# Will this change to a Trainium2 kernel pass its check?

The kernel runs 3 model parts in a row (unet, mamba780, pythia1b) on the 8 cores of one Trainium2 chip. It is written with Tile and Bass and kept as a source tree under src/, which a build step joins into one file. The check builds it, runs it in the instruction-level simulator with the race detector on, and compares the outputs with a reference. The source before the change passes.

## The change

~~~diff
--- a/src/common/groupnorm.py
+++ b/src/common/groupnorm.py
@@ -1,4 +1,5 @@
 from src.common import pe as pe_warm
+from src.common import rms
 from src.common.kit import ALU
 def moments(kit, n, i, rows):
     v, s = kit.nc.vector, kit.s
@@ -23,7 +24,7 @@
     v.wait_ge(s.dve, n.dve + 2)
     v.tensor_scalar(gs[:, 3:4], gs[:, 2:3], 0.0, eps, ALU.max, ALU.add).then_inc(s.dve)
     nc.gpsimd.wait_ge(s.dve, n.dve + 3)
-    nc.gpsimd.tensor_tensor(gs[:, 1:2], gs[:, 3:4], m["mhalf"][0:4], ALU.pow).then_inc(s.pool)
+    rms.inverse_root(kit, gs[:, 1:2], gs[:, 3:4], slice(0, 4)).then_inc(s.pool)
     pe_warm.warm(kit, idle, 4)
     pe.wait_ge(s.pool, n.pool + 1)
     pe.matmul(back[:, 0:2], m["back"][:, 0], gs[:, 0:2], start=True, stop=True)
--- /dev/null
+++ b/src/common/groups.py
@@ -0,0 +1,7 @@
+def group(i):
+    return slice(32 * (i % 4), 32 * (i % 4) + 32)
+def add_up(kit, out, tiles, columns):
+    for i in tiles:
+        mm = kit.nc.tensor.matmul(out[:, 32 * i : 32 * i + 32], columns(i), kit.m["sel4b"], start=True, stop=True)
+    return mm
+
--- /dev/null
+++ b/src/common/rms.py
@@ -0,0 +1,8 @@
+from src.common.kit import ALU
+def shifted(kit, out, sums, share, eps):
+    return kit.nc.vector.tensor_scalar(out, sums, share, eps, ALU.mult, ALU.add)
+def inverse_root(kit, out, value, rows=slice(0, 128)):
+    half = kit.m["mhalf"][rows]
+    half = half.to_broadcast([half.shape[0], value.shape[1]]) if value.shape[1] > 1 else half
+    return kit.nc.gpsimd.tensor_tensor(out, value, half, ALU.pow)
+
--- /dev/null
+++ b/src/common/softmax.py
@@ -0,0 +1,6 @@
+from src.common.kit import ACT, ALU, AX
+def negative_max(kit, out, scores):
+    return kit.nc.vector.tensor_reduce(out, scores, AX.X, ALU.max, negate=True)
+def exps(kit, out, scores, shift, total, scale=1.0):
+    return kit.nc.scalar.activation(out, scores, ACT.Exp, bias=shift, scale=scale, accum_out=total)
+
--- /dev/null
+++ b/src/mamba/decay.py
@@ -0,0 +1,28 @@
+from src.common.kit import ACT, ALU
+def products(kit, banks, b):
+    nc, m = kit.nc, kit.m
+    for i, bank in enumerate(banks):
+        for h in range(3):
+            ps = kit.ps[bank][:, 128 * h : 128 * h + 128]
+            for half in range(2):
+                col = 6 * b + 3 * i + h
+                nc.tensor.matmul(ps, m["dAb"][:, half, col : col + 1].to_broadcast([128, 128]), m["trib"], start=half == 0, stop=False)
+            mm = nc.tensor.matmul(ps, m["identb"], m["fence"], start=False, stop=True)
+        mm.then_inc(kit.s.pe)
+def exps(kit, n, b, groups, banks):
+    a, m, s = kit.nc.scalar, kit.m, kit.s
+    for i in range(2):
+        a.wait_ge(s.pe, n.pe + groups[i])
+        for h in range(3):
+            bias = m["nlr"][:, b, 3 * i + h : 3 * i + h + 1]
+            a.activation(m["fd"][:, 3 * i + h], kit.ps[banks[i]][:, 128 * h : 128 * h + 128], ACT.Exp, bias=bias).then_inc(s.act)
+def links(kit, b, slot, act):
+    v, m, s = kit.nc.vector, kit.m, kit.s
+    for h in range(6):
+        v.wait_ge(s.act, act + 1 + h)
+        v.tensor_tensor(m["lk"][:, slot, h], m["fd"][:, h], m["gT"][:, b], ALU.mult).then_inc(s.dve)
+def skip(kit, b, cols, head, count):
+    m, f = kit.m, kit.m["skp"][:, head : head + count].unsqueeze(2).to_broadcast([128, count, 64])
+    heads = lambda ap: ap.rearrange("p (h e) -> p h e", h=count)
+    kit.nc.gpsimd.tensor_tensor(heads(m["vs"][:, b, cols]), heads(m["vT"][:, b, cols]), f, ALU.mult).then_inc(kit.s.pool)
+
--- a/src/mamba/out.py
+++ b/src/mamba/out.py
@@ -1,4 +1,4 @@
-from src.common import exchange
+from src.common import exchange, rms
 from src.common.kit import ALU, AX
 from src.common.arena import F32
 from src.mamba.config import COLS, EPS, WO
@@ -13,9 +13,9 @@
     sums = Y[:, :, 384:386].bitcast(F32).rearrange("p r one -> p (r one)")
     v.tensor_reduce(r[:, 0:1], sums, AX.X, ALU.add).then_inc(s.dve)
     v.wait_ge(s.dve, n.dve + 1)
-    v.tensor_scalar(r[:, 0:1], r[:, 0:1], 1.0 / 3072.0, EPS, ALU.mult, ALU.add).then_inc(s.dve)
+    rms.shifted(kit, r[:, 0:1], r[:, 0:1], 1.0 / 3072.0, EPS).then_inc(s.dve)
     g.wait_ge(s.dve, n.dve + 2)
-    g.tensor_tensor(r[:, 1:2], r[:, 0:1], m["mhalf"], ALU.pow).then_inc(s.pool)
+    rms.inverse_root(kit, r[:, 1:2], r[:, 0:1]).then_inc(s.pool)
     pe.wait_ge(s.recv[LANE[b]], GATHERED[b])
     pe.wait_ge(s.ring[WO % 8], 16 * (WO // 8 + 1))
     pe.wait_ge(s.dve, n.dve)
--- a/src/mamba/prenorm.py
+++ b/src/mamba/prenorm.py
@@ -1,4 +1,4 @@
-from src.common import params
+from src.common import params, rms
 from src.common.kit import ACT, ALU
 from src.mamba.config import EPS, GA, PARAM_ROWS, TP, TV
 from src.mamba.weights import PARAM_LOADS
@@ -31,10 +31,10 @@
     x = m["G0"][:, :, 0:384]
     for engine in (v, a, g):
         engine.wait_ge(s.recv[5], 48)
+    a.activation(m["sqb"][:, 5:10], x[:, 5:10], ACT.Square).then_inc(s.act)
     for i in range(2):
         a.dma_start(out=m["dup"][96 + 16 * i : 112 + 16 * i], in_=x[0:16, 8 + i]).then_inc(s.par[3], 16)
     g.tensor_copy(m["dup"][0:96], x[0:96, 1]).then_inc(s.pool)
-    a.activation(m["sqb"][:, 5:10], x[:, 5:10], ACT.Square).then_inc(s.act)
     v.tensor_tensor(m["sqb"][:, 0:5], x[:, 0:5], x[:, 0:5], ALU.mult).then_inc(s.dve)
     for t in range(12):
         if t == 11:
@@ -51,9 +51,9 @@
             mm = pe.matmul(ss[:, b : b + 1], m["sqb"][:, t, 128 * b : 128 * b + 128], m["wts"][:, t : t + 1], start=t == 0, stop=t == 9)
     mm.then_inc(s.pe)
     v.wait_ge(s.pe, n.pe + 1)
-    v.tensor_scalar(m["rst"], ss, 1.0 / 1536.0, EPS, ALU.mult, ALU.add).then_inc(s.dve)
+    rms.shifted(kit, m["rst"], ss, 1.0 / 1536.0, EPS).then_inc(s.dve)
     g.wait_ge(s.dve, n.dve + 15)
-    g.tensor_tensor(m["rst"], m["rst"], m["mhalf"].to_broadcast([128, 3]), ALU.pow).then_inc(s.pool)
+    rms.inverse_root(kit, m["rst"], m["rst"]).then_inc(s.pool)
     return n._replace(pe=n.pe + 1, act=n.act + 1, dve=n.dve + 15, pool=n.pool + 2)
 def row(kit, n):
     nc, m, s = kit.nc, kit.m, kit.s
--- a/src/mamba/proj.py
+++ b/src/mamba/proj.py
@@ -1,6 +1,6 @@
 from src.common import exchange
 from src.common.kit import ACT, ALU
-from src.mamba import prenorm
+from src.mamba import decay, prenorm
 from src.mamba.config import DT, PG, U, Z
 PE_END, ACT_END, DVE_END, POOL_END = 22, 26, 32, 3
 Z_PE, Z_ACT, Z_DVE = {2: 4, 0: 6, 1: 8}, {2: 3, 0: 5, 1: 6}, {2: 2, 0: 4, 1: 5}
@@ -30,16 +30,6 @@
     for i, b in enumerate(chunks):
         mm = nc.tensor.transpose(kit.psb(bank)[:, 128 * i : 128 * i + 128], m["uS"][:, k, 128 * b : 128 * b + 128], m["identb"])
     mm.then_inc(kit.s.pe)
-def decays(kit, banks, b):
-    nc, m = kit.nc, kit.m
-    for i, bank in enumerate(banks):
-        for h in range(3):
-            ps = kit.ps[bank][:, 128 * h : 128 * h + 128]
-            for half in range(2):
-                col = 6 * b + 3 * i + h
-                nc.tensor.matmul(ps, m["dAb"][:, half, col : col + 1].to_broadcast([128, 128]), m["trib"], start=half == 0, stop=False)
-            mm = nc.tensor.matmul(ps, m["identb"], m["fence"], start=False, stop=True)
-        mm.then_inc(kit.s.pe)
 def run_pe(kit, n, xg_at):
     nc, m, s = kit.nc, kit.m, kit.s
     pe = nc.tensor
@@ -77,7 +67,7 @@
     conv(kit, 2, 0)
     act(6)
     dve(11)
-    decays(kit, (3, 4), 2)
+    decay.products(kit, (3, 4), 2)
     tile(kit, 0, m["mu"], 256)
     dve(12)
     conv(kit, 1, 1)
@@ -123,25 +113,13 @@
     a.activation(flat("ec"), kit.ps[6][:, 32:50], ACT.Exp).then_inc(s.act)
     a.activation(flat("elr"), flat("lr"), ACT.Exp).then_inc(s.act)
     a.activation(flat("dte"), flat("dte"), ACT.Exp).then_inc(s.act)
-    fades(kit, n, 2, (15, 16), (3, 4))
+    decay.exps(kit, n, 2, (15, 16), (3, 4))
     silu_conv(14, 2, 0)
     silu_conv(18, 1, 1)
     by_position(19, 2, 0)
     silu_conv(20, 5, 2)
     by_position(21, 1, 1)
     by_position(22, 5, 2)
-def fades(kit, n, b, groups, banks):
-    a, m, s = kit.nc.scalar, kit.m, kit.s
-    for i in range(2):
-        a.wait_ge(s.pe, n.pe + groups[i])
-        for h in range(3):
-            bias = m["nlr"][:, b, 3 * i + h : 3 * i + h + 1]
-            a.activation(m["fd"][:, 3 * i + h], kit.ps[banks[i]][:, 128 * h : 128 * h + 128], ACT.Exp, bias=bias).then_inc(s.act)
-def links(kit, b, slot, act):
-    v, m, s = kit.nc.vector, kit.m, kit.s
-    for h in range(6):
-        v.wait_ge(s.act, act + 1 + h)
-        v.tensor_tensor(m["lk"][:, slot, h], m["fd"][:, h], m["gT"][:, b], ALU.mult).then_inc(s.dve)
 def run_dve(kit, n):
     nc, m, s = kit.nc, kit.m, kit.s
     v = nc.vector
@@ -184,7 +162,7 @@
     v.tensor_tensor(flat("dte"), kit.ps[6][:, 32:50], flat("lr"), ALU.subtract).then_inc(s.dve)
     act(14)
     v.tensor_tensor(m["dte"], m["dte"], m["dt"], ALU.mult).then_inc(s.dve)
-    links(kit, 2, 0, n.act + 14)
+    decay.links(kit, 2, 0, n.act + 14)
     scaled(17, 0, 2)
     v.wait_ge(s.dve, n.dve + 16)
     factors(0, 2, 19)
@@ -196,11 +174,7 @@
     exchange.grant(kit, 2, [kit.m["Z2"]])
     for k in range(3):
         kit.nc.gpsimd.wait_ge(kit.s.act, n.act + (23, 25, 26)[k])
-        skip(kit, 2, slice(128 * k, 128 * k + 128), 2 * k, 2)
-def skip(kit, b, cols, head, count):
-    m, f = kit.m, kit.m["skp"][:, head : head + count].unsqueeze(2).to_broadcast([128, count, 64])
-    heads = lambda ap: ap.rearrange("p (h e) -> p h e", h=count)
-    kit.nc.gpsimd.tensor_tensor(heads(m["vs"][:, b, cols]), heads(m["vT"][:, b, cols]), f, ALU.mult).then_inc(kit.s.pool)
+        decay.skip(kit, 2, slice(128 * k, 128 * k + 128), 2 * k, 2)
 def run(kit, n, xg_at):
     run_pe(kit, n, xg_at)
     run_act(kit, n)
--- a/src/mamba/ssd.py
+++ b/src/mamba/ssd.py
@@ -1,7 +1,7 @@
 from src.common import exchange
 from src.common.arena import F32
 from src.common.kit import ACT, ALU
-from src.mamba import proj
+from src.mamba import decay
 from src.mamba.config import ORDER
 LANE = {2: 3, 0: 4, 1: 2}
 INSIDE, BEFORE, DECAY, TURNED = (0, 5, 0), (3, None, 2), (None, (1, 2), (1, 2)), (4, 4, 0)
@@ -27,18 +27,18 @@
 def values(kit, n, b):
     g, m, s = kit.nc.gpsimd, kit.m, kit.s
     g.tensor_tensor(heads(m["vdt"][:, b]), heads(m["vT"][:, b]), wide(m["dt"][:, b]), ALU.mult).then_inc(s.pool)
-    proj.skip(kit, b, slice(0, 384), 0, 6)
+    decay.skip(kit, b, slice(0, 384), 0, 6)
     return n._replace(pool=n.pool + 2)
 def decays(kit, n, i):
     s, b = kit.s, ORDER[i]
     kit.nc.tensor.wait_ge(s.act, n.act)
     kit.nc.tensor.wait_ge(s.dve, n.dve)
-    proj.decays(kit, DECAY[i], b)
+    decay.products(kit, DECAY[i], b)
     kit.nc.scalar.wait_ge(s.dve, n.dve)
-    proj.fades(kit, n, b, (1, 2), DECAY[i])
+    decay.exps(kit, n, b, (1, 2), DECAY[i])
     return n._replace(pe=n.pe + 2, act=n.act + 6)
 def links(kit, n, i, act):
-    proj.links(kit, ORDER[i], i % 2, act - 6)
+    decay.links(kit, ORDER[i], i % 2, act - 6)
     return n._replace(dve=n.dve + 6)
 def quadratic(kit, n, i, values_at, links_at):
     nc, m, s = kit.nc, kit.m, kit.s
--- a/src/pythia/attn.py
+++ b/src/pythia/attn.py
@@ -1,4 +1,6 @@
-from src.common.kit import ACT, ALU, AX
+from src.common import groups
+from src.common import softmax as steps
+from src.common.kit import ALU
 from src.pythia.config import FIRST, QKV, V
 from src.pythia.weights import PARAM_LOADS
 def project(kit, n, ready):
@@ -10,7 +12,7 @@
     pe.wait_ge(s.par[4], 16 * PARAM_LOADS)
     for t in range(16):
         pe.wait_ge(s.dve, ready)
-        g = slice(32 * (t % 4), 32 * (t % 4) + 32)
+        g = groups.group(t)
         for ps, a, b in halves:
             pe.matmul(ps[g], m["hA"][:, t], m["pqkv"][:, t, a:b], start=t < 4, stop=t >= 12 and t % 4 != 0)
     for ps, a, b in halves:
@@ -35,9 +37,7 @@
     flat, ps = m["qkvp"].rearrange("p k e -> p (k e)"), kit.ps[4][:, 0:192]
     nc.tensor.wait_ge(s.act, act)
     nc.tensor.wait_ge(s.dve, dve)
-    for i in range(6):
-        mm = nc.tensor.matmul(ps[:, 32 * i : 32 * i + 32], flat[:, 128 * i : 128 * i + 128], m["sel4b"], start=True, stop=True)
-    mm.then_inc(s.pe)
+    groups.add_up(kit, ps, range(6), lambda i: flat[:, 128 * i : 128 * i + 128]).then_inc(s.pe)
     v.wait_ge(s.pe, n.pe + 1)
     v.tensor_copy(m["qT"], ps[:, 0:64].rearrange("p (e t) -> p e t", e=2)).then_inc(s.dve)
     v.tensor_copy(m["qkvT"].rearrange("p k t -> p (k t)"), ps).then_inc(s.dve)
@@ -73,11 +73,11 @@
     nc, m, s = kit.nc, kit.m, kit.s
     v, sx, p = nc.vector, m["sx"], m["pr"][:, 0:129]
     v.wait_ge(s.dve, n.dve)
-    v.tensor_reduce(sx[:, 0:1], m["sall"][:, 0:129], AX.X, ALU.max, negate=True).then_inc(s.dve)
+    steps.negative_max(kit, sx[:, 0:1], m["sall"][:, 0:129]).then_inc(s.dve)
     v.wait_ge(s.dve, n.dve + 1)
     v.tensor_scalar_mul(sx[:, 1:2], sx[:, 0:1], 0.0625).then_inc(s.dve)
     nc.scalar.wait_ge(s.dve, n.dve + 2)
-    nc.scalar.activation(p, m["sall"][:, 0:129], ACT.Exp, bias=sx[:, 1:2], scale=0.0625, accum_out=sx[:, 2:3]).then_inc(s.act)
+    steps.exps(kit, p, m["sall"][:, 0:129], sx[:, 1:2], sx[:, 2:3], 0.0625).then_inc(s.act)
     v.wait_ge(s.act, n.act + 1)
     v.reciprocal(sx[:, 3:4], sx[:, 2:3]).then_inc(s.dve)
     v.wait_ge(s.dve, n.dve + 3)
--- a/src/pythia/ffn.py
+++ b/src/pythia/ffn.py
@@ -1,3 +1,4 @@
+from src.common import groups
 from src.common.kit import ACT, ALU
 from src.pythia.config import BU, DOWN, FIRST, OUT, UP
 BANKS = (1, 2, 3, 7)
@@ -8,7 +9,7 @@
         pe.wait_ge(s.ring[load % 8], 16 * (load // 8 + 1))
     for t in range(16):
         pe.wait_ge(s.dve, ready)
-        g = slice(32 * (t % 4), 32 * (t % 4) + 32)
+        g = groups.group(t)
         for i in range(2):
             mm = pe.matmul(kit.ps[(3, 7)[i]][g], m["hM"][:, t], m["pup"][:, t, 512 * i : 512 * i + 512], start=t < 4, stop=t >= 12)
     mm.then_inc(s.pe)
@@ -22,9 +23,7 @@
     ps = kit.ps[1][:, 0:256]
     nc.tensor.wait_ge(s.act, act)
     nc.tensor.wait_ge(s.dve, dve)
-    for k in range(8):
-        mm = nc.tensor.matmul(ps[:, 32 * k : 32 * k + 32], m["upS"][:, 128 * k : 128 * k + 128], m["sel4b"], start=True, stop=True)
-    mm.then_inc(s.pe)
+    groups.add_up(kit, ps, range(8), lambda k: m["upS"][:, 128 * k : 128 * k + 128]).then_inc(s.pe)
     bias = m["pp"][:, BU : BU + 8].unsqueeze(2).to_broadcast([128, 8, 32])
     nc.vector.wait_ge(s.pe, n.pe + 1)
     nc.vector.tensor_tensor(m["pre"], ps.rearrange("p (k t) -> p k t", k=8), bias, ALU.add).then_inc(s.dve)
@@ -33,7 +32,7 @@
     nc.scalar.activation(m["sx"][:, 4:5], m["mhalf"][0:32], ACT.Exp).then_inc(s.act)
     return n._replace(pe=n.pe + 1, act=n.act + 2, dve=n.dve + 1)
 def product(kit, i, lhs, rhs, last):
-    g = slice(32 * (i % 4), 32 * (i % 4) + 32)
+    g = groups.group(i)
     for k, bank in enumerate(BANKS):
         mm = kit.nc.tensor.matmul(kit.ps[bank][g], lhs, rhs[:, 512 * k : 512 * k + 512], start=i < 4, stop=last)
     return mm
@@ -58,10 +57,9 @@
         engine = (nc.vector, nc.scalar)[k % 2]
         engine.wait_ge(s.pe, n.pe + 1)
         (nc.scalar.copy(out, kit.ps[bank]).then_inc(s.act) if k % 2 else nc.vector.tensor_copy(out, kit.ps[bank]).then_inc(s.dve))
-    for c in range(16):
-        if c % 4 == 0:
-            pe.wait_ge(*((s.act, n.act + c // 8 + 1) if c // 4 % 2 else (s.dve, n.dve + c // 8 + 1)))
-        mm = pe.matmul(kit.ps[4][:, 32 * c : 32 * c + 32], m["dsb"][:, 128 * c : 128 * c + 128], m["sel4b"], start=True, stop=True)
+    for k in range(4):
+        pe.wait_ge(*((s.act, n.act + k // 2 + 1) if k % 2 else (s.dve, n.dve + k // 2 + 1)))
+        mm = groups.add_up(kit, kit.ps[4], range(4 * k, 4 * k + 4), lambda c: m["dsb"][:, 128 * c : 128 * c + 128])
     mm.then_inc(s.pe)
     nc.vector.wait_ge(s.pe, n.pe + 2)
     nc.vector.tensor_copy(m["part"], kit.ps[4].rearrange("p (c t) -> p c t", c=16)[:, :, FIRST:]).then_inc(s.dve)
--- a/src/pythia/final.py
+++ b/src/pythia/final.py
@@ -14,7 +14,7 @@
     ps = kit.ps[5][:, 0:384].rearrange("p (c t) -> p c t", c=16)
     for lo, hi in ((0, 12), (12, 16)):
         pe.matmul(ps[:, lo:hi], m["identb"], m["xs"][:, lo % 12 : lo % 12 + hi - lo, FIRST:], start=lo == 0, stop=False)
-    pe_warm.warm(kit, 4, 10)
+    pe_warm.warm(kit, 4, 18)
     pe.wait_ge(s.recv[0], 128)
     for r in range(8):
         mm = pe.matmul(kit.ps[5][:, 0:384], m["identb"], m["GP"][:, r], start=False, stop=r == 7)
--- a/src/pythia/norm.py
+++ b/src/pythia/norm.py
@@ -1,4 +1,4 @@
-from src.common import params
+from src.common import params, rms
 from src.common import pe as pe_warm
 from src.common.kit import ALU
 from src.pythia.config import BA, BD, BM, BO, EPS, GA, GM
@@ -40,7 +40,7 @@
     v.tensor_scalar_add(st[:, 26:27], st[:, 25:26], EPS).then_inc(s.dve)
     nc.gpsimd.wait_ge(s.pool, n.pool)
     nc.gpsimd.wait_ge(s.dve, n.dve + 6)
-    nc.gpsimd.tensor_tensor(st[:, 27:28], st[:, 26:27], m["mhalf"][R], ALU.pow).then_inc(s.pool)
+    rms.inverse_root(kit, st[:, 27:28], st[:, 26:27], R).then_inc(s.pool)
     rows = kit.ps[4][:, 0:64].rearrange("p (i k) -> p i k", i=2)
     for i, col in enumerate((24, 27)):
         if i:
--- a/src/schedule.py
+++ b/src/schedule.py
@@ -53,7 +53,7 @@
         turned = n.pe
         n = norm.setup(kit, n, 4)
         n = prenorm.setup(kit, n)
-        pe.warm(kit, 1, 20)
+        pe.warm(kit, 1, 12)
         n = block.project(kit, n)
         stream.hold(kit, s.pe, turned)
         at = pythia_weights.rest(kit, "pwo", OUT)
--- a/src/unet/attn.py
+++ b/src/unet/attn.py
@@ -1,6 +1,6 @@
 from concourse import bass
-from src.common import exchange
-from src.common.kit import ACT, ALU, AX, N
+from src.common import exchange, softmax
+from src.common.kit import ACT, ALU, N
 from src.unet.config import BK, BQ, BV, WK, WQ, WV
 PE_END, ACT_END, DVE_END = 31, 24, 32
 S_AT, T_AT = (4, 6, 8, 10, 13), (11, 15, 19, 23, 27)
@@ -101,7 +101,7 @@
         sm = m["smax"]
         for u in (2 * b, 2 * b + 1):
             a.wait_ge(s.dve, n.dve + MAX_AT[u])
-            a.activation(m["p"][:, u], kit.ps[banks(b)[u % 2]], ACT.Exp, bias=sm[:, u : u + 1], accum_out=sm[:, 10 + u : 11 + u]).then_inc(s.act)
+            softmax.exps(kit, m["p"][:, u], kit.ps[banks(b)[u % 2]], sm[:, u : u + 1], sm[:, 10 + u : 11 + u]).then_inc(s.act)
     def mixed(b):
         a.wait_ge(s.pe, n.pe + M_AT[b])
         a.activation(m["hs"][:, 128 * b : 128 * b + 128], kit.psb(4 + b % 2)[:, 512:640], ACT.Identity, bias=m["po"][:, BV, b // 4 : b // 4 + 1]).then_inc(s.act)
@@ -133,7 +133,7 @@
         v.wait_ge(s.pe, n.pe + S_AT[b])
         for h in range(2):
             u = 2 * b + h
-            v.tensor_reduce(sm[:, u : u + 1], kit.ps[banks(b)[h]], AX.X, ALU.max, negate=True).then_inc(s.dve)
+            softmax.negative_max(kit, sm[:, u : u + 1], kit.ps[banks(b)[h]]).then_inc(s.dve)
     query(0, 2)
     for b in range(3):
         maxima(b)
--- a/src/unet/conv.py
+++ b/src/unet/conv.py
@@ -1,4 +1,4 @@
-from src.common import exchange, groupnorm
+from src.common import exchange, groupnorm, groups
 from src.common import pe as pe_warm
 from src.unet import share
 from src.unet.config import B2, B3, C1, C2, EPS, G2, G3
@@ -32,7 +32,7 @@
     for t in range(10):
         nc.tensor.wait_ge(s.act, silu + share.chunk(t))
         for j, slot in enumerate(taps(t)):
-            g = slice(32 * (i % 4), 32 * (i % 4) + 32)
+            g = groups.group(i)
             mm = nc.tensor.matmul(ps[g], w[:, slot, 128:160], m["hp"][:, t, 1 + j : 513 + j], start=i < 4, stop=i >= 26)
             i += 1
     mm.then_inc(s.pe)
--- a/src/unet/output.py
+++ b/src/unet/output.py
@@ -1,4 +1,4 @@
-from src.common import exchange
+from src.common import exchange, groups
 from src.common.kit import ALU
 from src.unet import conv
 from src.unet.config import WO
@@ -10,7 +10,7 @@
     pe.wait_ge(s.recv[3], 16)
     pe.wait_ge(s.ring[WO % 8], 16 * (WO // 8 + 1))
     for t in range(8):
-        g = slice(32 * (t % 4), 32 * (t % 4) + 32)
+        g = groups.group(t)
         mm = pe.matmul(kit.ps[1][g], w[:, t, 128:160], m["Gm"][:, t, 0:512], start=t < 4, stop=t >= 4)
     mm.then_inc(s.pe)
     nc.scalar.wait_ge(s.pe, n.pe + 1)
--- a/src/unet/weights.py
+++ b/src/unet/weights.py
@@ -22,7 +22,12 @@
         rows = kit.ins["unet_w_" + name][j].rearrange("(r x) c -> r x c", x=160)
         loads.append((dst[:, 8 * j : 8 * j + 8], rows[:, 0:128].rearrange("r (k t) c -> r k (t c)", t=8)))
         loads.append((dst[:, 24 + 2 * j : 26 + 2 * j], rows[:, 128:160].rearrange("r (k t) c -> r k (t c)", t=2)))
-    return stream.issue(kit, at, [(d.rearrange("p t c -> p (t c)"), s) for d, s in loads])
+    loads = [(d.rearrange("p t c -> p (t c)"), s) for d, s in loads]
+    if at == C1:
+        at = stream.issue(kit, at, loads[:2])
+        stream.hold(kit, kit.s.recv[0], 32)
+        loads = loads[2:]
+    return stream.issue(kit, at, loads)
 def convs(kit):
     begin(kit)
     conv(kit, "c1", C1)
~~~

## Review

The diff mostly moves code into helpers, but src/unet/weights.py gains a stream.hold on recv[0] at 32 between the second and third load of C1, and prenorm, final and schedule change orders or warm counts. From the weights.py hunk: which loads stand on the stream around C1, and who calls conv?

~~~text
$ cat -n src/unet/weights.py | sed -n '1,50p'
1	from concourse import bass
2	from src.common import stream
3	from src.unet.config import C1, C2, HEAD_PARAMS, PARAMS, ROWS, WK, WQ, WV, X
4	def row(kit, name):
5	    vec = kit.ins["unet_" + name]
6	    return vec if len(vec.shape) == 2 else vec.unsqueeze(0)
7	def begin(kit):
8	    m = kit.m
9	    stream.issue(kit, X, [(m["xo"], kit.ins["unet_x"].rearrange("(b p) c -> p b c", p=128))])
10	    for i, name in enumerate(PARAMS):
11	        kit.nc.scalar.dma_start(out=m["urow"][i : i + 1], in_=row(kit, name)).then_inc(kit.s.par[0], 16)
12	def biases(kit):
13	    q, m = kit.nc.sync, kit.m
14	    for name, dst, i in ROWS:
15	        q.dma_start(out=m[dst][i : i + 1], in_=row(kit, name)).then_inc(kit.s.par[1], 16)
16	    for i, name in enumerate(HEAD_PARAMS):
17	        vec = kit.ins["unet_" + name].rearrange("(t k) -> t k", k=128)
18	        q.dma_start(out=m["hrow"][10 * i : 10 * i + 10], in_=vec).then_inc(kit.s.par[1], 16)
19	def conv(kit, name, at):
20	    dst, loads = kit.m[name], []
21	    for j in range(3):
22	        rows = kit.ins["unet_w_" + name][j].rearrange("(r x) c -> r x c", x=160)
23	        loads.append((dst[:, 8 * j : 8 * j + 8], rows[:, 0:128].rearrange("r (k t) c -> r k (t c)", t=8)))
24	        loads.append((dst[:, 24 + 2 * j : 26 + 2 * j], rows[:, 128:160].rearrange("r (k t) c -> r k (t c)", t=2)))
25	    return stream.issue(kit, at, [(d.rearrange("p t c -> p (t c)"), s) for d, s in loads])
26	def convs(kit):
27	    begin(kit)
28	    conv(kit, "c1", C1)
29	    biases(kit)
30	    for lane in range(3):
31	        stream.hold(kit, kit.s.recv[lane], 32)
32	    conv(kit, "c2", C2)
33	def heads(kit, name, at):
34	    core, loads = kit.core["sync"], []
35	    for lo, col in ((0, core * 128), (128, core // 4 * 128 + 1024)):
36	        dst = kit.m["w" + name][:, :, lo : lo + 128]
37	        rows = kit.ins["unet_w_" + name][:, bass.ds(col, 128)].rearrange("(r x) c -> r x c", x=160)
38	        loads.append((dst[:, 0:8], rows[:, 0:128].rearrange("r x c -> x r c")))
39	        loads += [(dst[:, 8 + a], rows[:, 128 + 16 * a : 144 + 16 * a]) for a in range(2)]
40	    return stream.issue(kit, at, loads)
41	def projections(kit, names):
42	    if "sync" not in kit.core:
43	        kit.core["sync"] = kit.nc.sync.partition_id()
44	    for name in names:
45	        at = heads(kit, name, {"k": WK, "q": WQ, "v": WV}[name])
46	    if "v" in names:
47	        src = kit.ins["unet_w_o"].rearrange("(t p) c -> p t c", p=128)
48	        stream.issue(kit, at, [(kit.m["wo"], src)])
~~~

The lines show convs (26-32) issues x, then c1, then biases on nc.sync, and held recv[0..2] at 32 only afterwards; the new hold puts loads 3 to 6 of c1 and the biases behind recv[0]. From stream.hold and stream.issue in the diff: on which engine does a hold block, and how is each load's semaphore chosen?

~~~text
$ cat -n src/common/stream.py | sed -n '1,30p'
1	from src.common.kit import RING
2	def hold(kit, sem, value):
3	    kit.nc.sync.wait_ge(sem, value)
4	def issue(kit, first, loads, engine=None):
5	    q, ring = engine or kit.nc.sync, kit.s.ring
6	    loads = list(loads)
7	    for i, (dst, src) in enumerate(loads, first):
8	        if i >= RING:
9	            q.wait_ge(ring[i % RING], 16 * (i // RING))
10	        q.dma_start(out=dst, in_=src).then_inc(ring[i % RING], 16)
11	    return first + len(loads)
12	def rows(tensor):
13	    return tensor.rearrange("(t p) c -> p t c", p=128)
~~~

hold is a wait_ge on nc.sync (stream.py:3) and issue queues DMAs on nc.sync unless an engine is given, using ring slot i modulo RING. So nc.sync now stops mid-c1. From the hold in the diff: where are recv, par and convs used across src, and who raises recv[0] or waits on what stands behind the hold?

~~~text
$ grep -rnE 's\.par\[[01]\]|convs\(|recv\[(lane|0|i|LANE)|intake\.|def (send|trigger|grant|push|share)' src
src/mamba/out.py:12:    v.wait_ge(s.recv[LANE[b]], GATHERED[b])
src/mamba/out.py:19:    pe.wait_ge(s.recv[LANE[b]], GATHERED[b])
src/pythia/final.py:5:def send(kit, n):
src/pythia/final.py:18:    pe.wait_ge(s.recv[0], 128)
src/schedule.py:17:    weights.convs(kit)
src/schedule.py:31:    n = intake.run(kit, n)
src/schedule.py:41:        g.wait_ge(s.recv[lane], count)
src/schedule.py:43:    g.wait_ge(s.recv[0], 128)
src/common/exchange.py:1:def grant(kit, which, bufs):
src/common/exchange.py:4:    kit.nc.gpsimd.remote_dma_broadcast_einops(dst, src, remote_sem=kit.s.recv[lane], local_sem=kit.s.sent, repeat=pattern, sizes=sizes or None)
src/common/exchange.py:5:def send(kit, lane, dst, src):
src/common/exchange.py:7:def send_rem(kit, lane, dst, src):
src/common/exchange.py:10:def send_woven(kit, lane, dst, src):
src/unet/intake.py:35:    nc.tensor.wait_ge(s.par[0], 16 * k)
src/unet/intake.py:47:    nc.tensor.wait_ge(s.par[1], 112)
src/unet/conv.py:52:    pe.wait_ge(s.par[1], 112)
src/unet/weights.py:11:        kit.nc.scalar.dma_start(out=m["urow"][i : i + 1], in_=row(kit, name)).then_inc(kit.s.par[0], 16)
src/unet/weights.py:15:        q.dma_start(out=m[dst][i : i + 1], in_=row(kit, name)).then_inc(kit.s.par[1], 16)
src/unet/weights.py:18:        q.dma_start(out=m["hrow"][10 * i : 10 * i + 10], in_=vec).then_inc(kit.s.par[1], 16)
src/unet/weights.py:26:def convs(kit):
src/unet/weights.py:31:        stream.hold(kit, kit.s.recv[lane], 32)
src/unet/share.py:10:def send_main(kit, rnd, lane, dst, src):
src/unet/share.py:12:def send_rem(kit, rnd, lane, dst, src):
src/unet/share.py:32:        v.wait_ge(s.recv[i], COUNT[rnd])
~~~

Readers of par[1], fed by biases (weights.py:15, 18) now behind the hold, are nc.tensor at intake.py:47 and pe at conv.py:52; schedule.py:31 runs intake. Hazard one: the first recv[0] send may need c1 loads or par[1]. From intake.py:47: what work precedes and follows that wait, and does the first send depend on it?

~~~text
$ cat -n src/unet/intake.py | sed -n '1,62p'
1	from concourse import bass
2	from src.common import consts, exchange, groupnorm, params
3	from src.common import pe as pe_warm
4	from src.unet import share
5	from src.unet.config import B1, EPS, G1, HEAD_PARAMS, PARAMS, X
6	def own(kit, n):
7	    nc, m, s = kit.nc, kit.m, kit.s
8	    v, a, g = nc.vector, nc.scalar, nc.gpsimd
9	    main, rem = kit.psb(5)[:, 0:512], kit.psb(6)[0:32, 0:512]
10	    for ap in (m["mv"], m["hp"][:, :, 1:2], m["hp"][:, :, 514:515]):
11	        v.memset(ap, 0.0).then_inc(s.dve)
12	    nc.tensor.wait_ge(s.pool, consts.IDENT)
13	    nc.tensor.wait_ge(s.ring[X], 16)
14	    for lo, hi, ps in ((128, 160, rem), (0, 128, main)):
15	        for b in range(4):
16	            mm = nc.tensor.transpose(ps[:, 128 * b : 128 * b + 128], m["xo"][:, b, lo:hi], m["identb"])
17	        mm.then_inc(s.pe)
18	    for group, dst, ps in ((1, m["hr"], rem), (2, m["hs"][:, 0:512], main)):
19	        a.wait_ge(s.pe, n.pe + group)
20	        a.copy(dst, ps).then_inc(s.act)
21	    v.wait_ge(s.dve, n.dve + 1)
22	    v.wait_ge(s.act, n.act + 1)
23	    v.bn_stats(m["bn"][0:32, 1, 0:6], m["hr"]).then_inc(s.dve)
24	    v.wait_ge(s.act, n.act + 2)
25	    v.bn_stats(m["bn"][:, 0, 0:6], m["hs"][:, 0:512]).then_inc(s.dve)
26	    g.wait_ge(s.act, n.act + 2)
27	    share.rem(kit, 0, 0)
28	    share.main(kit, 0, 0)
29	    n = n._replace(pe=n.pe + 2, act=n.act + 2, dve=n.dve + 5, sent=n.sent + 32)
30	    n = groupnorm.moments(kit, n, 1, 1)
31	    return groupnorm.moments(kit, n, 0, 1)
32	def parameters(kit, n):
33	    nc, m, s = kit.nc, kit.m, kit.s
34	    v, k = nc.vector, len(PARAMS)
35	    nc.tensor.wait_ge(s.par[0], 16 * k)
36	    params.turn(kit, m["urow"][:, 0:128], kit.psb(7)[:, 0:k])
37	    params.turn(kit, m["urow"][:, 128:160], kit.psb(7)[0:32, k : 2 * k]).then_inc(s.pe)
38	    v.memset(m["pc"], 0.0).then_inc(s.dve)
39	    v.wait_ge(s.dve, n.dve + 1)
40	    v.wait_ge(s.pe, n.pe + 1)
41	    v.tensor_copy(m["pc"][:, :, 0], kit.psb(7)[:, 0:k]).then_inc(s.dve)
42	    v.tensor_copy(m["pc"][0:32, :, 1], kit.psb(7)[0:32, k : 2 * k]).then_inc(s.dve)
43	    return n._replace(pe=n.pe + 1, dve=n.dve + 3)
44	def head_parameters(kit, n):
45	    nc, m, s = kit.nc, kit.m, kit.s
46	    g, core, k = nc.gpsimd, kit.core["gpsimd"], 10 * len(HEAD_PARAMS)
47	    nc.tensor.wait_ge(s.par[1], 112)
48	    nc.tensor.wait_ge(s.dve, n.dve)
49	    params.turn(kit, m["hrow"], kit.psb(7)[:, 0:k]).then_inc(s.pe)
50	    nc.vector.wait_ge(s.pe, n.pe + 1)
51	    nc.vector.tensor_copy(m["ph"], kit.psb(7)[:, 0:k]).then_inc(s.dve)
52	    g.wait_ge(s.dve, n.dve + 1)
53	    mine = m["ph"].rearrange("p (k t) -> p k t", t=10)
54	    g.tensor_copy(m["po"][:, :, 0:1], mine[:, :, bass.ds(core, 1)]).then_inc(s.pool)
55	    g.tensor_copy(m["po"][:, :, 1:2], mine[:, :, bass.ds(core // 4 + 8, 1)]).then_inc(s.pool)
56	    return n._replace(pe=n.pe + 1, dve=n.dve + 1, pool=n.pool + 2)
57	def run(kit, n):
58	    nc, m, s = kit.nc, kit.m, kit.s
59	    g = nc.gpsimd
60	    n = own(kit, n)
61	    n = parameters(kit, n)
62	    nc.tensor.wait_ge(s.pool, consts.GROUPS)
~~~

own (6-31) sends after X, identity and act waits: share.rem and share.main follow g.wait_ge at 26, ahead of parameters and with no par[1] wait; head_parameters waits par[1] at 47. From share.rem and share.main at intake.py:27-28: which recv lanes are raised, and by how much?

~~~text
$ cat -n src/unet/share.py | sed -n '1,50p'
1	from src.common import exchange
2	from src.common.kit import ACT, ALU
3	from src.unet.config import SPLIT
4	COUNT = (32, 64, 112)
5	CHUNKS = (0, 2, 4, 7, 10)
6	def parts(rnd):
7	    return (0, SPLIT[rnd]), (SPLIT[rnd], 512)
8	def chunk(t):
9	    return 1 + (t >= 2) + (t >= 4) + (t >= 7)
10	def send_main(kit, rnd, lane, dst, src):
11	    (exchange.send_woven if rnd < 2 else exchange.send)(kit, lane, dst[:, 0:8], src)
12	def send_rem(kit, rnd, lane, dst, src):
13	    if rnd < 2:
14	        exchange.send_woven(kit, lane, dst[:, 8:10], src)
15	    else:
16	        exchange.send_rem(kit, lane, dst, src)
17	def affine(kit, rnd):
18	    aff, dst = kit.m["aff"][:, rnd], kit.m["AF"][:, rnd]
19	    send_main(kit, rnd, 2, dst, aff[:, 0])
20	    send_rem(kit, rnd, 2, dst, aff[0:32, 1])
21	def main(kit, rnd, i):
22	    lo, hi = parts(rnd)[i]
23	    send_main(kit, rnd, i, kit.m["G"][:, :, lo:hi], kit.m["hs"][:, lo:hi])
24	def rem(kit, rnd, i):
25	    lo, hi = parts(rnd)[i]
26	    send_rem(kit, rnd, i, kit.m["G"][:, :, lo:hi], kit.m["hr"][:, lo:hi])
27	def normalize(kit, n, rnd):
28	    v, m, s = kit.nc.vector, kit.m, kit.s
29	    af = m["AF"][:, rnd]
30	    v.wait_ge(s.recv[2], COUNT[rnd])
31	    for i, (lo, hi) in enumerate(parts(rnd)):
32	        v.wait_ge(s.recv[i], COUNT[rnd])
33	        for t in range(10):
34	            v.tensor_scalar(m["hp"][:, t, 2 + lo : 2 + hi], m["G"][:, t, lo:hi], af[:, t, 0:1], af[:, t, 1:2], ALU.mult, ALU.add).then_inc(s.dve)
35	    return n._replace(dve=n.dve + 20)
36	def silu(kit, n, rnd):
37	    a, m, s = kit.nc.scalar, kit.m, kit.s
38	    for i, (lo, hi) in enumerate(parts(rnd)):
39	        for c in range(4):
40	            a.wait_ge(s.dve, n.dve - 20 + 10 * i + CHUNKS[c + 1])
41	            tiles = m["hp"][:, CHUNKS[c] : CHUNKS[c + 1], 2 + lo : 2 + hi]
42	            a.activation(tiles, tiles, ACT.Silu).then_inc(s.act)
43	    return n._replace(act=n.act + 8)
~~~

Round 0 of recv[0] is raised by share.main and share.rem with i=0 through send_woven (share.py:10-15); these lines pass no amount, and normalize waits for 32 in round 0 (share.py:4, 32). affine raises lane 2, not lane 0. From schedule.py:17 and 31: what stands ahead of intake, and what waits on sync between convs and intake?

~~~text
$ cat -n src/schedule.py | sed -n '1,76p'
1	from src.common import consts, exchange, pe, stream
2	from src.common.kit import N
3	from src.mamba import block, handover, out, prenorm, proj
4	from src.mamba import plan as mamba_plan
5	from src.mamba import weights as mamba_weights
6	from src.pythia import block as pythia_block
7	from src.pythia import cache, norm
8	from src.pythia import plan as pythia_plan
9	from src.pythia import weights as pythia_weights
10	from src.pythia.config import END, OUT, V
11	from src.unet import attn, conv, intake, output, weights
12	from src.unet import plan as unet_plan
13	GRANTS = 8
14	ROWS = [*consts.ROWS, *unet_plan.ROWS, *mamba_plan.ROWS, *pythia_plan.ROWS]
15	def early_loads(kit):
16	    recv = kit.s.recv
17	    weights.convs(kit)
18	    stream.hold(kit, recv[2], 64)
19	    weights.projections(kit, "kq")
20	    stream.hold(kit, recv[2], 112)
21	    weights.projections(kit, "v")
22	    at = mamba_weights.run(kit)
23	    stream.hold(kit, recv[4], 16)
24	    pythia_weights.cache(kit, "pK", at)
25	    stream.hold(kit, recv[5], 48)
26	    pythia_weights.cache(kit, "pV", V)
27	    pythia_weights.first(kit)
28	def unet(kit, n):
29	    n = consts.build(kit, n)
30	    early_loads(kit)
31	    n = intake.run(kit, n)
32	    n = conv.first(kit, n, mamba_weights.params)
33	    n = conv.second(kit, n, pythia_weights.parameters)
34	    n = attn.run(kit, n)
35	    pe.warm(kit, 2, 16)
36	    n = output.run(kit, n)
37	    return cache.turn(kit, n, range(6), (2, 6))
38	def settle(kit, n):
39	    g, s = kit.nc.gpsimd, kit.s
40	    for lane, count in ((5, 64), (6, 64), (7, 16)):
41	        g.wait_ge(s.recv[lane], count)
42	        g.sem_inc(s.rows, 1)
43	    g.wait_ge(s.recv[0], 128)
44	    g.wait_ge(s.sent, n.sent)
45	    g.wait_ge(s.gone, 16 * GRANTS)
46	    for i in range(8):
47	        g.wait_ge(s.ring[i], 16 * ((END - 1 - i) // 8 + 1))
48	    g.sem_inc(s.settled, 1)
49	def run(kit):
50	    s, m, done = kit.s, kit.m, {}
51	    with kit.tc.tile_critical(name="all", done=done):
52	        n = unet(kit, N())
53	        turned = n.pe
54	        n = norm.setup(kit, n, 4)
55	        n = prenorm.setup(kit, n)
56	        pe.warm(kit, 1, 20)
57	        n = block.project(kit, n)
58	        stream.hold(kit, s.pe, turned)
59	        at = pythia_weights.rest(kit, "pwo", OUT)
60	        at = pythia_weights.rest(kit, "pdB", at)
61	        for name, group in (("pdA", 8), ("pdC", 17)):
62	            stream.hold(kit, s.pe, n.pe - proj.PE_END + group)
63	            at = pythia_weights.rest(kit, name, at)
64	        n = block.scan(kit, n)
65	        values = n.pool - 5
66	        rows = n
67	        n, qkv = pythia_block.project(kit, n)
68	        stream.hold(kit, s.pe, qkv.pe)
69	        pythia_weights.rest(kit, "pdD", at)
70	        n = pythia_block.attend(kit, n, qkv, values)
71	        settle(kit, n)
72	        done[s.act, rows.act] = [m["y0n"]]
73	        done[s.pool, rows.pool] = [m["y0n"]]
74	        done[s.act, n.act] = done[s.dve, n.dve] = [m["orow"]]
75	        done[s.pool, n.pool] = []
76	        for i, b in enumerate((2, 0, 1)):
~~~

schedule.py:29-31 shows consts.build before early_loads, which calls convs at 17, and intake.run after, with no other sync hold between convs and the lane holds; sends leave on gpsimd. From exchange and consts.build named there: does any listed line of src/common wait on a ring, par or recv semaphore?

~~~text
$ grep -rnE 'wait_ge|sync|dma|then_inc|def |RING|IDENT|GROUPS|matmul|lane|sem_inc|semaphore|WARM' src/common
src/common/params.py:1:def load_rows(kit, engine, sem, rows, first, vec):
src/common/params.py:3:    engine.dma_start(out=rows[first : first + n], in_=vec.rearrange("(t k) -> t k", k=128)).then_inc(sem, 16)
src/common/params.py:4:def turn(kit, rows, ps):
src/common/kit.py:7:RING = 8
src/common/kit.py:16:    def __init__(self, tc):
src/common/kit.py:17:        self.pe, self.act, self.dve, self.pool = (tc.alloc_semaphore(f"{n}_at") for n in ("pe", "act", "dve", "pool"))
src/common/kit.py:18:        self.par = [tc.alloc_semaphore(f"par{i}") for i in range(5)]
src/common/kit.py:19:        self.ring = [tc.alloc_semaphore(f"ring{i}") for i in range(RING)]
src/common/kit.py:20:        self.sent, self.gone, self.rows, self.settled = (tc.alloc_semaphore(n) for n in ("sent", "gone", "rows", "settled"))
src/common/kit.py:21:        self.recv = [tc.alloc_semaphore(f"recv{i}", fresh=True) for i in range(LANES)]
src/common/kit.py:22:        self.credit = [tc.alloc_semaphore(f"credit{i}", fresh=True) for i in range(4)]
src/common/kit.py:23:def whole(tensor):
src/common/kit.py:26:    def __init__(self, tc, ins, outs, rows):
src/common/kit.py:34:    def psb(self, bank):
src/common/arena.py:6:def nbytes(shape, dtype):
src/common/arena.py:11:def check(rows):
src/common/arena.py:18:def place(nc, rows):
src/common/arena.py:22:def banks(nc):
src/common/stream.py:1:from src.common.kit import RING
src/common/stream.py:2:def hold(kit, sem, value):
src/common/stream.py:3:    kit.nc.sync.wait_ge(sem, value)
src/common/stream.py:4:def issue(kit, first, loads, engine=None):
src/common/stream.py:5:    q, ring = engine or kit.nc.sync, kit.s.ring
src/common/stream.py:8:        if i >= RING:
src/common/stream.py:9:            q.wait_ge(ring[i % RING], 16 * (i // RING))
src/common/stream.py:10:        q.dma_start(out=dst, in_=src).then_inc(ring[i % RING], 16)
src/common/stream.py:12:def rows(tensor):
src/common/consts.py:19:IDENT, GROUPS = 2, 9
src/common/consts.py:20:def build(kit, n):
src/common/consts.py:23:    def keep(ap, pattern, base, per_partition, op=ALU.is_ge, fill=0.0):
src/common/consts.py:24:        g.affine_select(ap, ap, pattern, op, fill, base=base, channel_multiplier=per_partition).then_inc(s.pool)
src/common/consts.py:26:        v.memset(m[name], value).then_inc(s.dve)
src/common/consts.py:27:    g.wait_ge(s.dve, n.dve + 1)
src/common/consts.py:29:    g.wait_ge(s.pool, n.pool + 1)
src/common/consts.py:30:    g.tensor_copy(m["identb"], m["identf"]).then_inc(s.pool)
src/common/consts.py:31:    g.wait_ge(s.dve, n.dve + 5)
src/common/consts.py:36:    g.wait_ge(s.pool, n.pool + 6)
src/common/consts.py:40:    g.wait_ge(s.dve, n.dve + 7)
src/common/consts.py:43:    v.wait_ge(s.pool, n.pool + 1)
src/common/consts.py:44:    v.tensor_reduce(m["sel4"], m["identf"].rearrange("p (g k) -> p k g", g=4), AX.X, ALU.add).then_inc(s.dve)
(79 lines in all)
~~~

The 40 lines listed do not reach exchange.py or pe.py, so waits of a send and the width of warm stay open; ring waits start at index RING=8 (kit.py:7, stream.py:8). Open hazards: recv[0] deadlock; warm 18 on bank 4, 12 on bank 1; scalar reorder; helper names. From send_woven and warm: does a send wait, and what does warm write?

~~~text
$ grep -rnE 'remote|trigger|warm|for _|grant|gone|sent|send|is_transpose|nc\.tensor|nc\.gpsimd|pe\.matmul|scratch' src/common
src/common/params.py:6:    return kit.nc.tensor.transpose(ps, rows, kit.m["identb"][0:k, 0:k])
src/common/kit.py:14:    sent: int = 0
src/common/kit.py:20:        self.sent, self.gone, self.rows, self.settled = (tc.alloc_semaphore(n) for n in ("sent", "gone", "rows", "settled"))
src/common/kit.py:24:    return tensor[tuple(slice(None) for _ in tensor.shape)]
src/common/consts.py:22:    v, g = nc.vector, nc.gpsimd
src/common/exchange.py:1:def grant(kit, which, bufs):
src/common/exchange.py:2:    kit.nc.gpsimd.remote_sem_update_broadcast(kit.s.credit[which], kit.s.gone, release=bufs)
src/common/exchange.py:4:    kit.nc.gpsimd.remote_dma_broadcast_einops(dst, src, remote_sem=kit.s.recv[lane], local_sem=kit.s.sent, repeat=pattern, sizes=sizes or None)
src/common/exchange.py:5:def send(kit, lane, dst, src):
src/common/exchange.py:7:def send_rem(kit, lane, dst, src):
src/common/exchange.py:10:def send_woven(kit, lane, dst, src):
src/common/groupnorm.py:1:from src.common import pe as pe_warm
src/common/groupnorm.py:14:    v, pe, gs = nc.vector, nc.tensor, m["gs"]
src/common/groupnorm.py:17:    pe.matmul(sums, m["indr"], m["mv"][0:32, 1, 0::2], start=True, stop=False)
src/common/groupnorm.py:18:    pe.matmul(sums, m["indm"], m["mv"][:, 0, 0::2], start=False, stop=True).then_inc(s.pe)
src/common/groupnorm.py:25:    nc.gpsimd.wait_ge(s.dve, n.dve + 3)
src/common/groupnorm.py:26:    nc.gpsimd.tensor_tensor(gs[:, 1:2], gs[:, 3:4], m["mhalf"][0:4], ALU.pow).then_inc(s.pool)
src/common/groupnorm.py:27:    pe_warm.warm(kit, idle, 4)
src/common/groupnorm.py:29:    pe.matmul(back[:, 0:2], m["back"][:, 0], gs[:, 0:2], start=True, stop=True)
src/common/groupnorm.py:30:    pe.matmul(back[:, 2:4], m["back"][:, 1], gs[:, 0:2], start=True, stop=True).then_inc(s.pe)
src/common/pe.py:1:def warm(kit, bank, count):
src/common/pe.py:3:    for _ in range(count):
src/common/pe.py:4:        kit.nc.tensor.matmul(kit.ps[bank], kit.m["ones"], rhs, start=True, stop=True)
~~~

The listed exchange.py lines are remote calls on gpsimd with no wait among them, and warm repeats one matmul into the same bank (pe.py:3-4), so a count changes no address. Left open is the consumer side of c1. From conv.py:52 and taps in the diff: which ring slots does conv.first wait for before it reads c1, and where does par[1] stand?

~~~text
$ cat -n src/unet/conv.py | sed -n '1,75p'
1	from src.common import exchange, groupnorm
2	from src.common import pe as pe_warm
3	from src.unet import share
4	from src.unet.config import B2, B3, C1, C2, EPS, G2, G3
5	BANKS = ((5, 6, 7, 0, 1), (2, 3, 4, 5, 6))
6	IDLE = (2, 7)
7	def taps(t):
8	    return [8 * j + t if t < 8 else 16 + 2 * j + t for j in range(3)]
9	def bias(kit, out, row, cols, width, **flags):
10	    ones = kit.m["ones"][0 : row.shape[0], 0:1].to_broadcast([row.shape[0], width])
11	    return kit.nc.tensor.matmul(out, row[:, cols], ones, **flags)
12	def part(kit, w, row, ps, lo, hi, tiles, residual, silu=None):
13	    nc, m, s = kit.nc, kit.m, kit.s
14	    if tiles[0] == 0:
15	        if silu is not None:
16	            nc.tensor.wait_ge(s.act, silu + 1)
17	        bias(kit, ps, row, slice(0, 128), hi - lo, start=True, stop=False)
18	    for t in tiles:
19	        if silu is not None:
20	            nc.tensor.wait_ge(s.act, silu + share.chunk(t))
21	        for j, slot in enumerate(taps(t)):
22	            stop = t == 9 and j == 2 and not residual
23	            mm = nc.tensor.matmul(ps, w[:, slot, 0:128], m["hp"][:, t, 1 + lo + j : 1 + hi + j], start=False, stop=stop)
24	    if residual and tiles[-1] == 9:
25	        for b in range(lo // 128, (hi + 127) // 128):
26	            a, z = max(lo, 128 * b), min(hi, 128 * b + 128)
27	            mm = nc.tensor.matmul(ps[:, a - lo : z - lo], m["xo"][:, b, 0:128], m["identb"][:, a % 128 : a % 128 + z - a], start=False, stop=z == hi)
28	    return mm
29	def rest(kit, w, ps, silu):
30	    nc, m, s = kit.nc, kit.m, kit.s
31	    i = 0
32	    for t in range(10):
33	        nc.tensor.wait_ge(s.act, silu + share.chunk(t))
34	        for j, slot in enumerate(taps(t)):
35	            g = slice(32 * (i % 4), 32 * (i % 4) + 32)
36	            mm = nc.tensor.matmul(ps[g], w[:, slot, 128:160], m["hp"][:, t, 1 + j : 513 + j], start=i < 4, stop=i >= 26)
37	            i += 1
38	    mm.then_inc(s.pe)
39	def total(kit, row, out, residual):
40	    nc, m, s = kit.nc, kit.m, kit.s
41	    nc.tensor.matmul(out, m["sel4"], m["rp"], start=True, stop=False)
42	    for b in range(4 if residual else 0):
43	        nc.tensor.matmul(out[:, 128 * b : 128 * b + 128], m["xo"][:, b, 128:160], m["identb"], start=False, stop=False)
44	    bias(kit, out, row, slice(128, 160), 512, start=False, stop=True).then_inc(s.pe)
45	def run(kit, n, rnd, name, load, residual):
46	    nc, m, s = kit.nc, kit.m, kit.s
47	    v, pe, a, g = nc.vector, nc.tensor, nc.scalar, nc.gpsimd
48	    w, row = m[name], m[name.replace("c", "crow")]
49	    (_, cut), _ = share.parts(rnd)
50	    banks = [kit.ps[i] for i in BANKS[rnd - 1]]
51	    p0, p1, rem = banks[0][:, 0:cut], banks[2][:, 0 : 512 - cut], banks[3][0:32]
52	    pe.wait_ge(s.par[1], 112)
53	    for i in range(6):
54	        pe.wait_ge(s.ring[(load + i) % 8], 16 * ((load + i) // 8 + 1))
55	    part(kit, w, row, p0, 0, cut, range(10), residual, n.act - 8).then_inc(s.pe)
56	    rest(kit, w, banks[1], n.act - 4)
57	    part(kit, w, row, p1, cut, 512, range(4), residual)
58	    pe.wait_ge(s.dve, n.dve + 3)
59	    total(kit, row, rem, residual)
60	    part(kit, w, row, p1, cut, 512, range(4, 10), residual).then_inc(s.pe)
61	    pe_warm.warm(kit, IDLE[rnd - 1], 4)
62	    v.wait_ge(s.sent, n.sent)
63	    v.wait_ge(s.pe, n.pe + 1)
64	    v.tensor_copy(m["hs"][:, 0:cut], p0).then_inc(s.dve)
65	    v.bn_stats(m["bn"][:, 0, 0:6], p0).then_inc(s.dve)
66	    v.wait_ge(s.pe, n.pe + 2)
67	    v.tensor_copy(m["rp"], banks[1]).then_inc(s.dve)
68	    v.wait_ge(s.pe, n.pe + 3)
69	    v.tensor_copy(m["hr"], rem).then_inc(s.dve)
70	    v.bn_stats(m["bn"][0:32, 1, 0:6], rem).then_inc(s.dve)
71	    at = groupnorm.moments(kit, n._replace(dve=n.dve + 5), 1, 1).dve
72	    g.wait_ge(s.credit[0], 16 * rnd)
73	    g.wait_ge(s.dve, n.dve + 1)
74	    share.main(kit, rnd, 0)
75	    g.wait_ge(s.dve, n.dve + 4)
~~~

conv.py:52-54 waits par[1] at 112 and all six c1 ring slots before any use of w, so late loads only delay it; the first send is earlier, in own. Left open: removed names and imports in the diff (ACT and AX in pythia/attn.py, proj in ssd.py, skip, fades). Does any use of them remain, or a local that shadows groups or decay?

~~~text
$ grep -rnE '\bAX\b|\bproj\.(decays|fades|links|skip)|\b(fades|skip|decays|links)\(|\b(groups|softmax|steps|rms|decay)\b|pythia/attn.*ACT|ACT\.(Exp|Identity|Copy)' src
src/mamba/proj.py:33:def decays(kit, banks, b):
src/mamba/proj.py:80:    decays(kit, (3, 4), 2)
src/mamba/proj.py:114:    a.activation(m["dl"], m["dl"], ACT.Exp, scale=-1.0).then_inc(s.act)
src/mamba/proj.py:123:    a.activation(flat("ec"), kit.ps[6][:, 32:50], ACT.Exp).then_inc(s.act)
src/mamba/proj.py:124:    a.activation(flat("elr"), flat("lr"), ACT.Exp).then_inc(s.act)
src/mamba/proj.py:125:    a.activation(flat("dte"), flat("dte"), ACT.Exp).then_inc(s.act)
src/mamba/proj.py:126:    fades(kit, n, 2, (15, 16), (3, 4))
src/mamba/proj.py:133:def fades(kit, n, b, groups, banks):
src/mamba/proj.py:136:        a.wait_ge(s.pe, n.pe + groups[i])
src/mamba/proj.py:139:            a.activation(m["fd"][:, 3 * i + h], kit.ps[banks[i]][:, 128 * h : 128 * h + 128], ACT.Exp, bias=bias).then_inc(s.act)
src/mamba/proj.py:140:def links(kit, b, slot, act):
src/mamba/proj.py:187:    links(kit, 2, 0, n.act + 14)
src/mamba/proj.py:199:        skip(kit, 2, slice(128 * k, 128 * k + 128), 2 * k, 2)
src/mamba/proj.py:200:def skip(kit, b, cols, head, count):
src/mamba/ssd.py:30:    proj.skip(kit, b, slice(0, 384), 0, 6)
src/mamba/ssd.py:32:def decays(kit, n, i):
src/mamba/ssd.py:36:    proj.decays(kit, DECAY[i], b)
src/mamba/ssd.py:38:    proj.fades(kit, n, b, (1, 2), DECAY[i])
src/mamba/ssd.py:40:def links(kit, n, i, act):
src/mamba/ssd.py:41:    proj.links(kit, ORDER[i], i % 2, act - 6)
src/mamba/ssd.py:93:        n = decays(kit, n, i)
src/mamba/ssd.py:94:        n = links(kit, n, i, n.act)
src/mamba/out.py:2:from src.common.kit import ALU, AX
src/mamba/out.py:14:    v.tensor_reduce(r[:, 0:1], sums, AX.X, ALU.add).then_inc(s.dve)
src/mamba/prenorm.py:13:    nc.scalar.activation(m["aneg"], m["alog"], ACT.Exp).then_inc(s.act)
src/pythia/attn.py:1:from src.common.kit import ACT, ALU, AX
src/pythia/attn.py:72:def softmax(kit, n):
src/pythia/attn.py:76:    v.tensor_reduce(sx[:, 0:1], m["sall"][:, 0:129], AX.X, ALU.max, negate=True).then_inc(s.dve)
src/pythia/attn.py:80:    nc.scalar.activation(p, m["sall"][:, 0:129], ACT.Exp, bias=sx[:, 1:2], scale=0.0625, accum_out=sx[:, 2:3]).then_inc(s.act)
src/pythia/block.py:5:    def decays(kit, n):
src/pythia/block.py:6:        decayed.append(ssd.decays(kit, n, 2))
src/pythia/block.py:9:    n = ssd.links(kit, n, 2, decayed[0].act)
src/pythia/block.py:25:    n = attn.softmax(kit, n)
src/pythia/ffn.py:33:    nc.scalar.activation(m["sx"][:, 4:5], m["mhalf"][0:32], ACT.Exp).then_inc(s.act)
src/pythia/cache.py:2:def turn(kit, n, groups, banks):
src/pythia/cache.py:8:    for i, group in enumerate(groups):
src/pythia/cache.py:20:    k = len(groups)
src/common/kit.py:6:AX = mybir.AxisListType
src/common/consts.py:2:from src.common.kit import ALU, AX
src/common/consts.py:44:    v.tensor_reduce(m["sel4"], m["identf"].rearrange("p (g k) -> p k g", g=4), AX.X, ALU.add).then_inc(s.dve)
(45 lines in all)
~~~

The printed part of the list shows the removed proj calls only at lines the diff replaces and ACT in pythia/attn.py only at its import and line 80; five lines were cut off, so shadowing in src/unet stays unproven. Next is the scalar reorder from the prenorm.py hunk: which waits precede both the Square and the dup loads, and who waits for each?

~~~text
$ cat -n src/mamba/prenorm.py | sed -n '22,75p'
22	    v.wait_ge(s.dve, n.dve + 5)
23	    for k in range(5):
24	        for j in range(4):
25	            col = TV + 3 * j + k if k < 3 else TP + 2 * j + k - 3
26	            v.tensor_scalar_mul(m["dg"][:, 4 * k + j], m["identb"], m["pm"][:, col : col + 1]).then_inc(s.dve)
27	    return n._replace(pe=n.pe + 1, act=n.act + 1, dve=n.dve + 26)
28	def run(kit, n):
29	    nc, m, s = kit.nc, kit.m, kit.s
30	    v, a, pe, g = nc.vector, nc.scalar, nc.tensor, nc.gpsimd
31	    x = m["G0"][:, :, 0:384]
32	    for engine in (v, a, g):
33	        engine.wait_ge(s.recv[5], 48)
34	    for i in range(2):
35	        a.dma_start(out=m["dup"][96 + 16 * i : 112 + 16 * i], in_=x[0:16, 8 + i]).then_inc(s.par[3], 16)
36	    g.tensor_copy(m["dup"][0:96], x[0:96, 1]).then_inc(s.pool)
37	    a.activation(m["sqb"][:, 5:10], x[:, 5:10], ACT.Square).then_inc(s.act)
38	    v.tensor_tensor(m["sqb"][:, 0:5], x[:, 0:5], x[:, 0:5], ALU.mult).then_inc(s.dve)
39	    for t in range(12):
40	        if t == 11:
41	            v.wait_ge(s.par[3], 32)
42	            v.wait_ge(s.pool, n.pool + 1)
43	        v.tensor_scalar_mul(m["xg"][:, t], x[:, t % 10] if t < 11 else m["dup"], m["pm"][:, GA + t : GA + t + 1]).then_inc(s.dve)
44	    v.wait_ge(s.sent, n.sent)
45	    v.memset(m["up"][:, :, 0:3], 0.0).then_inc(s.dve)
46	    ss = kit.ps[7][:, 0:3]
47	    for b in range(3):
48	        for t in range(10):
49	            if b == 0 and t in (0, 5):
50	                pe.wait_ge(*((s.act, n.act + 1) if t else (s.dve, n.dve + 1)))
51	            mm = pe.matmul(ss[:, b : b + 1], m["sqb"][:, t, 128 * b : 128 * b + 128], m["wts"][:, t : t + 1], start=t == 0, stop=t == 9)
52	    mm.then_inc(s.pe)
53	    v.wait_ge(s.pe, n.pe + 1)
54	    v.tensor_scalar(m["rst"], ss, 1.0 / 1536.0, EPS, ALU.mult, ALU.add).then_inc(s.dve)
55	    g.wait_ge(s.dve, n.dve + 15)
56	    g.tensor_tensor(m["rst"], m["rst"], m["mhalf"].to_broadcast([128, 3]), ALU.pow).then_inc(s.pool)
57	    return n._replace(pe=n.pe + 1, act=n.act + 1, dve=n.dve + 15, pool=n.pool + 2)
58	def row(kit, n):
59	    nc, m, s = kit.nc, kit.m, kit.s
60	    nc.tensor.wait_ge(s.pool, n.pool)
61	    for b in range(3):
62	        lhs = m["rst"][:, b : b + 1].to_broadcast([128, 128])
63	        mm = nc.tensor.matmul(kit.ps[6][:, 128 * b : 128 * b + 128], lhs, m["identf"], start=True, stop=True)
64	    mm.then_inc(s.pe)
65	    nc.scalar.wait_ge(s.pe, n.pe + 1)
66	    nc.scalar.copy(m["rbc"], kit.ps[6][:, 0:384]).then_inc(s.act)
67	    return n._replace(pe=n.pe + 1, act=n.act + 1)
~~~

Both orders keep recv[5] at 48 (prenorm.py:33) ahead on scalar; xg waits par[3] at 32 (41) for dup, and tensor waits act n.act+1 (50) for the Square: that reorder is closed. Among the chains over several engines left from the diff is mamba/out.py: do the waits around r and the pow match the helper's engines, and what does the tensor queue wait for?

~~~text
$ cat -n src/mamba/out.py | sed -n '1,50p'
1	from src.common import exchange
2	from src.common.kit import ALU, AX
3	from src.common.arena import F32
4	from src.mamba.config import COLS, EPS, WO
5	from src.mamba.ssd import LANE
6	GATHERED = {2: 32, 0: 32, 1: 144}
7	ZLANE = {2: 5, 0: 6, 1: 7}
8	def run(kit, n, b, bank):
9	    nc, m, s = kit.nc, kit.m, kit.s
10	    v, pe, g = nc.vector, nc.tensor, nc.gpsimd
11	    Y, r, ps = m[f"Y{b}"], m["mrs"][:, b], kit.ps[bank][:, 0:COLS]
12	    v.wait_ge(s.recv[LANE[b]], GATHERED[b])
13	    sums = Y[:, :, 384:386].bitcast(F32).rearrange("p r one -> p (r one)")
14	    v.tensor_reduce(r[:, 0:1], sums, AX.X, ALU.add).then_inc(s.dve)
15	    v.wait_ge(s.dve, n.dve + 1)
16	    v.tensor_scalar(r[:, 0:1], r[:, 0:1], 1.0 / 3072.0, EPS, ALU.mult, ALU.add).then_inc(s.dve)
17	    g.wait_ge(s.dve, n.dve + 2)
18	    g.tensor_tensor(r[:, 1:2], r[:, 0:1], m["mhalf"], ALU.pow).then_inc(s.pool)
19	    pe.wait_ge(s.recv[LANE[b]], GATHERED[b])
20	    pe.wait_ge(s.ring[WO % 8], 16 * (WO // 8 + 1))
21	    pe.wait_ge(s.dve, n.dve)
22	    pe.wait_ge(s.act, n.act)
23	    for k in range(24):
24	        lhs = Y[:, k // 3, 128 * (k % 3) : 128 * (k % 3) + 128]
25	        mm = pe.matmul(ps, lhs, m["mwo"][:, k], start=k == 0, stop=k == 23)
26	    mm.then_inc(s.pe)
27	    v.wait_ge(s.pool, n.pool + 1)
28	    v.wait_ge(s.pe, n.pe + 1)
29	    v.scalar_tensor_tensor(m["yo"][:, b], ps, r[:, 1:2], m["xres"][:, b], ALU.mult, ALU.add).then_inc(s.dve)
30	    g.wait_ge(*((s.credit[2], 32) if b == 2 else (s.credit[3], 16)))
31	    g.wait_ge(s.dve, n.dve + 3)
32	    exchange.send(kit, ZLANE[b], m[f"Z{b}"], m["yo"][:, b])
33	    return n._replace(pe=n.pe + 1, dve=n.dve + 3, pool=n.pool + 1, sent=n.sent + 16)
34	def store(kit, b):
35	    kit.nc.sync.dma_start(out=kit.outs[1][128 * b : 128 * b + 128], in_=kit.m[f"Z{b}"].rearrange("p r c -> p (r c)"))
~~~

out.py:16-29 keeps the same waits around r: gpsimd waits dve at 17, vector waits pool at 27, and the tensor queue waits on recv, ring, dve and act at 19-22, so the helpers change no order. Left unread: the last five name matches, the build step and the rhs line of warm. Does the check on the changed kernel bear out that the early hold is harmless?

## Verdict

1. The change puts a sync wait for recv[0] at 32 after two c1 loads (weights.py:19-32), reorders scalar work in prenorm, alters two warm counts and moves code into helpers.
2. Weightiest risk, a deadlock: four c1 loads and the biases (par[1]) now stand behind recv[0]. The round 0 lane 0 sends are in own (intake.py:26-28). Their chain needs ring[X] (13), issued before c1 in convs (weights.py:9, 27-28), identb from gpsimd (12), two transpose groups and two scalar copies. The par[1] wait is in head_parameters (intake.py:47), and c1 is awaited at conv.py:52-54, both after own. The listed exchange lines show no wait. No cycle.
3. Counts: conv.py:53-54 waits all six ring slots, and issue gets the advanced index (stream.py:7-11), so slots are unchanged. recv[0] at 32 was already awaited at weights.py:31, later on the same queue, so no new increment is likely to meet it.
4. Scalar reorder: both stay behind recv[5] (prenorm.py:33); par[3] (41) guards dup, act (50) guards sqb. Closed.
5. Warm: one matmul repeated in one bank (pe.py:3-4), uncounted; a different count adds no address.
6. Helpers: out.py:16-29, prenorm.py:53-56, the matmul loops and softmax calls keep operands and counts. Shadowing in unlisted matches and the build step that joins the tree remain open, weighed as unlikely.

Forecast: passes.

## The check

~~~text
tile_stack_unet_mamba780_pythia1b.py: 40 modules, 1890 lines
Relative error of output 0 in the simulator: 3.719e-03
Relative error of output 1 in the simulator: 5.310e-03
Relative error of output 2 in the simulator: 6.141e-03
1 passed
~~~

## What the pass rests on

The kernel passed, as the answer said, with outputs within 6.141e-03 of the reference. Its safety rests most on the count 32 of the new hold: round 0 sends of lane 0 leave own (intake.py:26-28) ahead of par[1] and c1. Does the run stop once the hold asks for the 64 of round 1 (share.py:4), whose send stands behind conv.py:52-54?

The count 32 lets the hold on nc.sync end with the round 0 arrivals of recv[0], which need neither the biases nor the last four c1 loads. At 64 it asks for round 1, whose send at conv.py:74 stands behind the tensor waits for par[1] at 112 and six c1 ring slots (conv.py:52-54). The biases and the last four c1 loads are queued on nc.sync behind the hold, so every core should stand still: sync waits for recv[0], tensor for par[1], and neither can go first.

~~~diff
--- a/src/unet/weights.py
+++ b/src/unet/weights.py
@@ -25,7 +25,7 @@
     loads = [(d.rearrange("p t c -> p (t c)"), s) for d, s in loads]
     if at == C1:
         at = stream.issue(kit, at, loads[:2])
-        stream.hold(kit, kit.s.recv[0], 32)
+        stream.hold(kit, kit.s.recv[0], 64)
         loads = loads[2:]
     return stream.issue(kit, at, loads)
 def convs(kit):
~~~

Deadlock, likely in the run rather than at the build: nc.sync waits for recv0 at 64 and the tensor engine waits for par1 at 112, with no output compared.

~~~text
tile_stack_unet_mamba780_pythia1b.py: 40 modules, 1890 lines
E   concourse.bass_interp.DeadlockException: Deadlock detected!
Core 5 deadlocked waiting for Sem122 (recv0), sem=32 is_ge 64 in I-282
Core 5 deadlocked waiting for Sem103 (dve_at), sem=30 is_ge 33 in I-543
Core 5 deadlocked waiting for Sem106 (par1), sem=0 is_ge 112 in I-492
Core 5 deadlocked waiting for Sem101 (pe_at), sem=5 is_ge 6 in I-495
Core 5 deadlocked waiting for Sem103 (dve_at), sem=30 is_ge 31 in I-3304
(cores stuck: [0, 1, 2, 3, 4, 5, 6, 7]; every core's waits and its program are in check.log)
1 failed
~~~

## Why

In src/unet/weights.py the new hold stops nc.sync until recv[0] reaches 32, with the last four c1 loads and the biases queued behind it. The change passes there because own in src/unet/intake.py issues the round 0 sends of lane 0 without those loads; the tensor waits for par[1] and for the c1 ring slots come later. With only the count raised to 64, which takes in round 1, the run deadlocked: core 5 printed recv0 at 32 of 64 and par1 at 0 of 112. No ring wait is printed. The prenorm reorder, warm counts and helpers were not tested apart.

In these runs, a recv[0] hold on nc.sync passed when it counted sends that needed no load queued behind it, and deadlocked when it counted a send that did.

Read before the verdict: src/unet/weights.py:1-50, src/common/stream.py:1-30, src/unet/intake.py:1-62, src/unet/share.py:1-50, src/schedule.py:1-76, src/unet/conv.py:1-75, src/mamba/prenorm.py:22-75, src/mamba/out.py:1-50.
